# Will this change to a Trainium2 kernel pass its check?

The kernel runs 3 model parts in a row (f5, fnetb, gmlpl) on the 8 cores of one Trainium2 chip. It is written with Tile and Bass and kept as a source tree under src/, which a build step joins into one file. The check builds it, runs it in the instruction-level simulator with the race detector on, and compares the outputs with a reference. The source before the change passes.

## The change

~~~diff
--- a/src/common/consts.py
+++ b/src/common/consts.py
@@ -39,10 +39,11 @@
         token, index = (nc.inline_tensor(x, name=n) for x, n in zip(order(), ("order_f32", "index_f32")))
         return [(self.order[:, :], token[:, :]), (self.index[:, :], index[:].partition_broadcast(128))]
     def fill(self, nc, s):
-        self.ready = s.up("dve", nc.vector.tensor_copy(self.all[:, 0:EARLY], self.raw[:, :]))
-        self.filled = s.up("pool", nc.gpsimd.memset(self.minus_half[:, :], -0.5))
-        s.up("pool", nc.gpsimd.memset(self.ones[:, :], 1.0))
-        s.keep(self.raw[:, :], self.all[:, :], self.ones[:, :], self.minus_half[:, :], by="pe dve pool")
+        self.filled = s.up("pool", nc.gpsimd.memset(self.ones[:, :], 1.0))
+        s.up("pool", nc.gpsimd.memset(self.minus_half[:, :], -0.5))
+        s.up("pool", nc.gpsimd.tensor_copy(self.all[:, 0:EARLY], self.raw[:, :]))
+        s.keep(self.raw[:, :], self.ones[:, :], by="pe pool")
+        s.keep(self.all[:, :], self.minus_half[:, :], by="pool")
     def fill_rest(self, nc, s):
         s.up("pool", nc.gpsimd.tensor_copy(self.all[:, EARLY:], self.raw_rest[:, :]))
         s.keep(self.raw_rest[:, :], self.all[:, :], by="pool")
--- a/src/f5/attention.py
+++ b/src/f5/attention.py
@@ -71,21 +71,27 @@
 def attend(nc, arena, b, consts, early, s):
     at = Attention(nc, arena, b, consts, s, early.col("b_v"))
     ahead = iter([(n, i) for n in range(UNITS) for i in range(3)] + [None] * AHEAD)
-    for a in range(KT):
-        if a < AHEAD:
-            at.maximum(*next(ahead))
-        made = project.values(nc, arena, s, b, a)
-        if a == 1:
+    for a in range(AHEAD):
+        at.maximum(*next(ahead))
+        if a < 3:
+            made = project.values(nc, arena, s, b, a)
+        if a == 0:
             q = project.second_half(nc, arena, s, b, consts)
-        if a % 3 == 2:
-            at.line = project.keep_values(nc, arena, s, b, a // 3, made)
-    at.mixed = at.line
+        if a == 2:
+            at.mixed = project.keep_values(nc, arena, s, b, 0, made)
+        if a == 3:
+            at.row(0)
     for n in range(UNITS):
-        at.row(n)
         for i in range(3):
+            if n < UNITS - 1 and i == 2:
+                at.row(n + 1)
             at.weight(n, 2 * i)
             at.weight(n, 2 * i + 1)
-            if (n, i) == (1, 2):
+            if n == 0:
+                made = project.values(nc, arena, s, b, 3 + i, at.mixed)
+            if (n, i) == (0, 2):
+                at.mixed = project.keep_values(nc, arena, s, b, 1, made)
+            if (n, i) == (1, 1):
                 s.wait(nc.tensor, at.line)
                 mod = modulate.total(nc, s, b, consts, arena.bank(7, modulate.FAR, at=384), b.far, modulate.NEAR, early.col("b_mod", modulate.NEAR, modulate.FAR))
                 at.line = modulate.turn(nc, s, b, consts, arena.bank(7, 128, rows=48), mod)
--- a/src/f5/config.py
+++ b/src/f5/config.py
@@ -5,6 +5,6 @@
 EPS = 1e-6
 SCALE = 0.125
 PER_CORE = D // CORES
-WARM_MOD, WARM_MIX, WARM_NORM = 4, 18, 9
+WARM_MIX, WARM_NORM = 18, 9
 WARM_STEP = 5
 
--- a/src/f5/front.py
+++ b/src/f5/front.py
@@ -5,11 +5,11 @@
 def near(nc, arena, s, b, consts):
     consts.fill(nc, s)
     out = arena.bank(0, modulate.NEAR, at=SPARE)
-    s.wait(nc.tensor, modulate.silu_cond(nc, s, b))
+    s.wait(nc.tensor, modulate.silu_cond(nc, s, b, consts, arena.bank16(1, 1, at=2 * SPARE)))
     mark = modulate.product(nc, s, b, b.w_near, modulate.NEAR, out)
-    modulate.rows(nc, s, consts, out, b.near_part, arena.bank(1, 128, rows=modulate.NEAR, at=SPARE), b.near_rows, mark)
-    s.keep(b.w_near[:, :], b.silu16[:, :], by="pe act")
-    s.keep(b.cond[:, :], b.half[:, :], b.silu[:, :], b.near_rows[:, :], by="act")
+    modulate.rows(nc, s, consts, b.near_part, arena.bank(1, 128, rows=modulate.NEAR, at=SPARE), b.near_rows, modulate.copy(nc, s, out, b.near_part, mark))
+    s.keep(b.w_near[:, :], b.silu16[:, :], b.cond[:, :], by="pe act")
+    s.keep(b.half[:, :], b.silu[:, :], b.near_rows[:, :], by="act")
     s.keep(b.near_part[:, :], *arena.banks(0), by="pe act")
 def run(nc, arena, s, b, consts, early):
     turned = early.transpose(nc, s, arena.bank16(0, early.n, at=2 * SPARE + 32), consts)
@@ -17,28 +17,31 @@
     first.stats(0)
     first.stats_by_act(1)
     early.copy(nc, s, turned)
-    s.wait(nc.tensor, early.ready)
     first.stats(2)
-    first.scale(2, "pool")
+    spread = rope.spread(nc, s, b)
     first.scale_by_act(0)
     first.stats(3)
     first.finish(1)
-    spread = rope.spread(nc, s, b)
     first.stats_by_act(4)
     first.stats(5)
-    first.scale(1, "dve")
-    first.scale(3, "dve")
+    first.scale_by_act(2)
+    first.scale(1)
+    first.scale(3)
     modulate.add_one(nc, s, early)
     first.finish(4)
-    first.scale(5, "dve")
-    first.scale(4, "dve")
-    for a, n in ((2, 2), (0, 6), (1, 0), (3, 0), (5, 0)):
+    first.scale(5)
+    first.scale(4)
+    s.wait(nc.tensor, early.ready)
+    for a, n in ((0, 14), (1, 2), (3, 2), (5, 2), (2, 0)):
         first.turn(a)
         if n:
             warm(nc, arena, consts, 0, n, cols=128, at=SPARE)
-    first.turn(4)
+    mod = modulate.total(nc, s, b, consts, arena.bank(1, modulate.NEAR, at=SPARE), b.near, 0, early.col("b_mod", 0, modulate.NEAR))
+    first.turn(4, {1: mod})
     rope.turn(nc, arena, s, b, consts, spread)
     first.keep()
-    s.keep(early.rows[:, :], early.cols[:, :], by="pe act pool")
-    s.keep(consts.all[:, :], *arena.banks(*range(8)), by="pe act")
+    s.at(mod, b.mod[:, :])
+    s.keep(b.near[:, :, :], consts.raw[:, :], by="pe")
+    s.keep(early.rows[:, :], early.cols[:, :], by="pe act dve pool")
+    s.keep(consts.all[:, :], *arena.banks(*range(8)), by="pe act dve")
 
--- a/src/f5/ln1.py
+++ b/src/f5/ln1.py
@@ -25,21 +25,21 @@
         s.wait(nc.vector, self.squares)
         s.wait(nc.gpsimd, s.up("dve", nc.vector.tensor_scalar(var, var, 1.0 / D, EPS, ALU.mult, ALU.add)))
         self.known[a] = s.up("pool", nc.gpsimd.tensor_tensor(b.rstd6[:, a, :], var, self.consts.minus_half[:, :], ALU.pow))
-    def scale(self, a, line):
-        s, b = self.s, self.b
-        engine, (shift, op) = {"dve": self.nc.vector, "pool": self.nc.gpsimd}[line], self.shift[a]
-        s.wait(engine, self.known[a])
-        self.ready[a] = s.up(line, engine.tensor_scalar(b.x[a], b.x[a], shift, b.rstd6[:, a, :], op, ALU.mult))
+    def scale(self, a):
+        nc, s, b, (shift, op) = self.nc, self.s, self.b, self.shift[a]
+        s.wait(nc.vector, self.known[a])
+        self.ready[a] = s.up("dve", nc.vector.tensor_scalar(b.x[a], b.x[a], shift, b.rstd6[:, a, :], op, ALU.mult))
     def scale_by_act(self, a):
         nc, s, b = self.nc, self.s, self.b
         bias = b.nbias6[:, a, :]
         s.wait(nc.vector, self.known[a])
         s.wait(nc.scalar, s.up("dve", nc.vector.tensor_scalar(bias, self.shift[a][0], -1.0, b.rstd6[:, a, :], ALU.mult, ALU.mult)))
         self.ready[a] = s.up("act", nc.scalar.activation(b.x[a], b.x[a], ACTF.Identity, bias=bias, scale=b.rstd6[:, a, :]))
-    def turn(self, a):
+    def turn(self, a, busy={}):
         nc, s, b = self.nc, self.s, self.b
         s.wait(nc.tensor, self.ready[a])
-        for k in range(KD):
+        for k in sorted(range(KD), key=lambda k: k in busy):
+            s.wait(nc.tensor, busy.get(k))
             out = self.arena.bank16(k, 128, at=a * 128)
             last = nc.tensor.transpose(out, b.x[a][:, k * 128 : (k + 1) * 128], self.consts.eye)
         return s.up("pe", last)
--- a/src/f5/loads.py
+++ b/src/f5/loads.py
@@ -5,16 +5,20 @@
     rows = [256 * (2 - a // 2) + 128 * (a % 2) for a in range(6)]
     x = [(dst, chunks(ins["f5_x"][first : first + 128, :])) for first, dst in zip(rows, b.x.all())]
     w_mod = ins["f5_w_mod"]
-    stream.load([(b.cond[:, :], ins["f5_cond"].rearrange("o p -> p o"))], nc.scalar)
-    stream.load([(b.w_near[:, :], w_mod[:, 0 : 2 * D]), x[0]])
+    part = lambda dst, first, n: [(dst[:, m * D : (m + 1) * D], w_mod[:, (first + m) * D : (first + m + 1) * D]) for m in range(n)]
+    stream.load([(b.cond[:, :], ins["f5_cond"])], nc.scalar)
+    stream.together(part(b.w_near, 0, 2))
+    stream.load(consts.early(nc), nc.scalar)
+    stream.load([x[0]])
     stream.load([x[1]], nc.scalar)
-    stream.load([*consts.early(nc), x[2]])
+    stream.load([x[2]])
     stream.together([early.load(name, ins["f5_" + name]) for name in ("b_mod", "b_q", "b_k", "b_v")], nc.scalar)
     stream.load(x[3:])
     stream.together([(b.cs[:, i, :, :], chunks(ins["f5_" + n])) for i, n in enumerate(("cos", "sin"))])
     stream.load([(dst[:, :, :], chunks(ins["f5_w_" + n])) for n, dst in (("k", b.wk), ("q", b.wq))])
     stream.load(consts.next())
-    stream.load([(b.w_far[:, :], w_mod[:, 2 * D :]), (b.wv[:, :, :], chunks(ins["f5_w_v"]))])
+    stream.together(part(b.w_far, 2, 4))
+    stream.load([(b.wv[:, :, :], chunks(ins["f5_w_v"]))])
     names = [(f"{v}_a{i}", f"fnetb_{v}_a{i}") for i in (0, 1) for v in "gb"] + [("g_g", "gmlpl_g_a0"), ("g_b", "gmlpl_b_a0")]
     names += [("b_up", "f5_b_up"), ("b_up0", "fnetb_b_m0up"), ("b_up1", "fnetb_b_m1up")]
     stream.together([cols.load(name, ins[src]) for name, src in names])
--- a/src/f5/modulate.py
+++ b/src/f5/modulate.py
@@ -3,17 +3,21 @@
 ALU, ACTF = mybir.AluOpType, mybir.ActivationFunctionType
 NEAR, FAR = 2 * KD, 4 * KD
 ROWS = 16
-def silu_cond(nc, s, b):
-    s.up("act", nc.scalar.activation(b.silu[:, :], b.cond[:, :], ACTF.Tanh, scale=0.5))
-    s.wait(nc.scalar, s.up("act", nc.scalar.activation(b.half[:, :], b.cond[:, :], ACTF.Identity, scale=0.5)))
+def silu_cond(nc, s, b, consts, out):
+    s.wait(nc.tensor, consts.filled)
+    s.wait(nc.scalar, s.up("pe", nc.tensor.transpose(out, b.cond[:, :], consts.ones[0:1, 0:1])))
+    s.up("act", nc.scalar.activation(b.silu[:, :], out, ACTF.Tanh, scale=0.5))
+    s.wait(nc.scalar, s.up("act", nc.scalar.activation(b.half[:, :], out, ACTF.Identity, scale=0.5)))
     return s.up("act", nc.scalar.activation(b.silu16[:, :], b.silu[:, :], ACTF.Identity, bias=b.half[:, :], scale=b.half[:, :]))
 def product(nc, s, b, w, n, out):
     for j in range(n):
         last = nc.tensor.matmul(out[:, j : j + 1], w[:, j * 128 : (j + 1) * 128], b.silu16[:, :], start=True, stop=True)
     return s.up("pe", last)
-def rows(nc, s, consts, out, part, turned, dst, mark):
+def copy(nc, s, out, part, mark):
     s.wait(nc.scalar, mark)
-    s.wait(nc.tensor, s.up("act", nc.scalar.copy(part[:, :], out)))
+    return s.up("act", nc.scalar.copy(part[:, :], out))
+def rows(nc, s, consts, part, turned, dst, copied):
+    s.wait(nc.tensor, copied)
     s.wait(nc.scalar, s.up("pe", nc.tensor.transpose(turned, part[:, :], consts.eye32)))
     return s.up("act", nc.scalar.copy(dst[:, :], turned))
 def add_one(nc, s, early):
--- a/src/f5/plan.py
+++ b/src/f5/plan.py
@@ -31,7 +31,7 @@
             stats6=([128, KT, 2, 6], F32), mv6=([128, KT, 2], F32), rstd6=([128, KT, 1], F32), nbias6=([128, KT, 1], F32))
         lay(Region(zones["fnet"][0] + 4096, 3072), cos2=([128, KT, 128], BF16), sin2=([128, KT, 128], BF16))
         lay(Region(zones["f5"][0] + 6 * 1024, 1024), near_rows=([16, 128], F32), far_rows=([32, 128], F32))
-        lay(Region(*zones["f5"]), cs=([128, 2, KT, 32], BF16), cosT=([128, T], BF16), sinT=([128, T], BF16), near_part=([128, 16], F32), far_part=([128, 32], F32), cond=([128, 1], BF16), half=([128, 1], F32),
+        lay(Region(*zones["f5"]), cs=([128, 2, KT, 32], BF16), cosT=([128, T], BF16), sinT=([128, T], BF16), near_part=([128, 16], F32), far_part=([128, 32], F32), cond=([1, 128], BF16), half=([128, 1], F32),
             x_own=([OWN, D], BF16), gates=([OWN, 2, D], F32),
             nbias=([128, 3, 1], F32), mod=([128, 48], F32), modT=([48, 128], F32),
             silu=([128, 1], F32), silu16=([128, 1], BF16), stats=([128, 3, 2, 6], F32), mv=([128, 3, 2], F32),
--- a/src/f5/project.py
+++ b/src/f5/project.py
@@ -6,6 +6,7 @@
 HALF = T // 2
 BY_ACT = (1, 4, 6)
 QUERY, KEY = 0, 1
+Q_FIRST = 5
 def hidden(nc, arena, s, b):
     mod, marks = b.mod, []
     for k in range(KD):
@@ -16,9 +17,9 @@
         else:
             marks.append(s.up("dve", nc.vector.tensor_scalar(dst, src, scale, shift, ALU.mult, ALU.add)))
     return marks, {bank: rope.take(nc, arena, s, b, bank, marks[bank]) for bank in range(2, 8)}
-def accumulate(nc, arena, s, b, part, marks, free):
+def accumulate(nc, arena, s, b, part, chunks, marks, free=()):
     done = []
-    for k in range(KD):
+    for k in chunks:
         s.wait(nc.tensor, marks[k], *(free if k == 0 else ()))
         for h in range(2):
             out = arena.bank((2, 0)[part] + h, HALF)
@@ -55,40 +56,39 @@
     return filled
 def run(nc, arena, s, b, early, consts, stream):
     filled = prepare(nc, s, b)
-    ready = modulate.total(nc, s, b, consts, arena.bank(1, modulate.NEAR, at=384), b.near, 0, early.col("b_mod", 0, modulate.NEAR))
-    s.wait(nc.vector, ready)
+    marks, taken = hidden(nc, arena, s, b)
     stream.step(nc.vector)
-    s.wait(nc.scalar, ready)
-    marks, taken = hidden(nc, arena, s, b)
-    k_done = accumulate(nc, arena, s, b, KEY, marks, marks[0:2])
-    q_done = accumulate(nc, arena, s, b, QUERY, marks, (taken[2], taken[3]))
+    k_done = accumulate(nc, arena, s, b, KEY, range(KD), marks, marks[0:2])
+    accumulate(nc, arena, s, b, QUERY, range(0, Q_FIRST), marks, (taken[2], taken[3]))
     s.wait(nc.vector, *taken.values())
     k = angled(nc, s, b, early, KEY, halves(arena.psum[0][:, :]), halves, k_done[1])
+    turned = [rotate(nc, arena, s, b, consts, KEY, h, 4 + h, k, taken[4], taken[5]) for h in range(2)]
+    q_done = accumulate(nc, arena, s, b, QUERY, range(Q_FIRST, KD), marks)
     q = [angled(nc, s, b, early, QUERY, arena.bank(2 + h, HALF), half(h), q_done[h]) for h in range(2)]
-    turned = [rotate(nc, arena, s, b, consts, KEY, h, 4 + h, k, taken[4], taken[5]) for h in range(2)]
     far = arena.bank(6, modulate.FAR)
     made = modulate.product(nc, s, b, b.w_far, modulate.FAR, far)
     first = rotate(nc, arena, s, b, consts, QUERY, 0, 7, q[0])
-    k0 = operand(nc, s, b, KEY, 0, halves(arena.psum[2][:, :]), halves, turned[1])
+    k0, k1 = (operand(nc, s, b, KEY, head, halves(arena.psum[2][:, :]), halves, turned[1]) for head in range(2))
+    copied = modulate.copy(nc, s, far, b.far_part, made)
     q0 = operand(nc, s, b, QUERY, 0, arena.bank(7, HALF), half(0), first)
-    k1 = operand(nc, s, b, KEY, 1, halves(arena.psum[2][:, :]), halves, turned[1])
+    sent = modulate.rows(nc, s, consts, b.far_part, arena.bank(6, 128, rows=modulate.FAR, at=128), b.far_rows, copied)
     q1 = operand(nc, s, b, QUERY, 1, arena.bank(7, HALF), half(0), first)
-    sent = modulate.rows(nc, s, consts, far, b.far_part, arena.bank(6, 128, rows=modulate.FAR, at=128), b.far_rows, made)
     for mark, tensors in ((filled, (b.v[:, :, :, :], b.q0[:, :], b.q1[:, :], b.k0[:, :], b.k1[:, :])), (k0, (b.k0[:, :],)), (k1, (b.k1[:, :], *arena.banks(4))),
                           (q0, (b.q0[:, :],)), (q1, (b.q1[:, :],)), (q[1][1], (b.cosT[:, :], b.sinT[:, :], b.qcos[:, :], b.qsin[:, :], early.cols[:, :], *arena.banks(0, 2))),
                           (turned[1], (b.kcos[:, :], b.ksin[:, :])), (marks[7], (b.hT[:, :, :], b.mod[:, :])), (marks[6], (b.hT[:, :, :], b.mod[:, :])),
                           (taken[7], (b.cosT[:, :], b.sinT[:, :])), (q_done[1], (b.hT[:, :, :], b.wq[:, :, :], b.wk[:, :, :])),
-                          (first, (b.qcos[:, :], b.qsin[:, :])), (made, (b.w_far[:, :], b.silu16[:, :])), (sent, (b.far_rows[:, :], b.far_part[:, :], *arena.banks(6)))):
+                          (first, (b.qcos[:, :], b.qsin[:, :])), (made, (b.w_far[:, :], b.silu16[:, :])), (sent, (b.far_rows[:, :], b.far_part[:, :], *arena.banks(6))),
+                          (q1, arena.banks(6))):
         s.at(mark, *tensors)
-    s.keep(b.near[:, :, :], consts.raw[:, :], consts.all[:, :], by="pe")
-def values(nc, arena, s, b, a):
-    g, i = a // 3, a % 3
+    s.keep(consts.raw[:, :], consts.all[:, :], by="pe")
+def values(nc, arena, s, b, a, free=None):
+    s.wait(nc.tensor, free)
     for k in range(KD):
-        last = nc.tensor.matmul(arena.bank(6 + g, 128, at=i * 128), b.hT[:, k, a * 128 : (a + 1) * 128], b.wv[:, k, :], start=k == 0, stop=k == KD - 1)
+        last = nc.tensor.matmul(arena.bank(6, 128, at=a % 3 * 128), b.hT[:, k, a * 128 : (a + 1) * 128], b.wv[:, k, :], start=k == 0, stop=k == KD - 1)
     return s.up("pe", last)
 def keep_values(nc, arena, s, b, g, mark):
     dst = b.v[:, 3 * g : 3 * g + 3, :, 0:E]
-    src = arena.bank(6 + g, 384).rearrange("p (i h e) -> p i h e", i=3, h=2)
+    src = arena.bank(6, 384).rearrange("p (i h e) -> p i h e", i=3, h=2)
     s.wait(nc.scalar, mark)
     return s.up("act", nc.scalar.copy(dst, src))
 def second_half(nc, arena, s, b, consts):
--- a/src/f5/stages.py
+++ b/src/f5/stages.py
@@ -1,7 +1,7 @@
 from src.common.exchange import gather_halves, open_to, scatter_columns, share_tokens, to_first, to_sibling
 from src.common.warm import keep_warm
 from src.f5 import attention, front, modulate, project, tail
-from src.f5.config import D, WARM_MIX, WARM_MOD
+from src.f5.config import D, WARM_MIX
 from src.f5.loads import first_loads, own_rows
 from src.fnetb import loads, tables, vectors
 from src.outputs import y0_move
@@ -15,7 +15,6 @@
         gather_halves(cc, b.near, b.near_rows[:, :])
         with sections.open("front", "pe act dve pool") as s:
             front.run(nc, arena, s, b, consts, early)
-        keep_warm(nc, arena, sections, consts, 0, WARM_MOD, cols=128, at=384)
         with sections.open("consts", "pool") as s:
             consts.fill_rest(nc, s)
     with open_to(tc, b.mixR[:, :, :], b.far[:, :, :], sems=2) as cc:
~~~

## Review

The diff changes the order and the waits of the transposes called from src/f5/front.py. What do the lines of src/f5/ln1.py, which the diff edits at turn and scale, show about which banks the transposes write and what they wait for?

~~~text
$ cat -n src/f5/ln1.py | sed -n '1,60p'
1	from src.common.norm import ACTF, ALU, Norm
2	from src.f5.config import D, EPS, KD, KT
3	class FirstNorm:
4	    def __init__(self, nc, arena, s, b, consts):
5	        self.nc, self.arena, self.s, self.b, self.consts = nc, arena, s, b, consts
6	        self.known, self.ready, self.shift, self.squares = [None] * KT, [None] * KT, [None] * KT, None
7	    def stats(self, a):
8	        nc, s, b = self.nc, self.s, self.b
9	        norm = Norm(nc, s, EPS, b.stats6[:, a, :, :], b.mv6[:, a, :], b.rstd6[:, a, :], self.consts.minus_half[:, :])
10	        for j in range(2):
11	            norm.part(j, b.x[a][:, j * 512 : (j + 1) * 512])
12	        norm.finish()
13	        self.known[a], self.shift[a] = norm.ready, (b.mv6[:, a, 0:1], ALU.subtract)
14	    def stats_by_act(self, a):
15	        nc, s, b = self.nc, self.s, self.b
16	        total, minus = b.mv6[:, a, 0:1], b.nbias6[:, a, :]
17	        s.wait(nc.scalar, self.squares)
18	        s.wait(nc.scalar, s.up("act", nc.scalar.activation(b.junk[:, :], b.x[a], ACTF.Identity, accum_out=total)))
19	        s.wait(nc.scalar, s.up("act", nc.scalar.activation(minus, total, ACTF.Identity, scale=-1.0 / D)))
20	        self.squares = s.up("act", nc.scalar.activation(b.junk[:, :], b.x[a], ACTF.Square, bias=minus, accum_out=b.mv6[:, a, 1:2]))
21	        self.shift[a] = (minus, ALU.add)
22	    def finish(self, a):
23	        nc, s, b = self.nc, self.s, self.b
24	        var = b.mv6[:, a, 1:2]
25	        s.wait(nc.vector, self.squares)
26	        s.wait(nc.gpsimd, s.up("dve", nc.vector.tensor_scalar(var, var, 1.0 / D, EPS, ALU.mult, ALU.add)))
27	        self.known[a] = s.up("pool", nc.gpsimd.tensor_tensor(b.rstd6[:, a, :], var, self.consts.minus_half[:, :], ALU.pow))
28	    def scale(self, a, line):
29	        s, b = self.s, self.b
30	        engine, (shift, op) = {"dve": self.nc.vector, "pool": self.nc.gpsimd}[line], self.shift[a]
31	        s.wait(engine, self.known[a])
32	        self.ready[a] = s.up(line, engine.tensor_scalar(b.x[a], b.x[a], shift, b.rstd6[:, a, :], op, ALU.mult))
33	    def scale_by_act(self, a):
34	        nc, s, b = self.nc, self.s, self.b
35	        bias = b.nbias6[:, a, :]
36	        s.wait(nc.vector, self.known[a])
37	        s.wait(nc.scalar, s.up("dve", nc.vector.tensor_scalar(bias, self.shift[a][0], -1.0, b.rstd6[:, a, :], ALU.mult, ALU.mult)))
38	        self.ready[a] = s.up("act", nc.scalar.activation(b.x[a], b.x[a], ACTF.Identity, bias=bias, scale=b.rstd6[:, a, :]))
39	    def turn(self, a):
40	        nc, s, b = self.nc, self.s, self.b
41	        s.wait(nc.tensor, self.ready[a])
42	        for k in range(KD):
43	            out = self.arena.bank16(k, 128, at=a * 128)
44	            last = nc.tensor.transpose(out, b.x[a][:, k * 128 : (k + 1) * 128], self.consts.eye)
45	        return s.up("pe", last)
46	    def keep(self):
47	        b = self.b
48	        self.s.keep(*b.x.all(), b.junk[:, :], b.stats6[:, :, :, :], b.mv6[:, :, :], b.rstd6[:, :, :], b.nbias6[:, :, :], self.consts.minus_half[:, :], by="pe act dve pool")
~~~

The lines show turn writing tile a at 16-bit column a * 128 of bank k, one bank per k, after ready[a]. The diff gives turn(4) a wait on mod, which modulate.total makes in bank 1. What does modulate.total in src/f5/modulate.py wait for, and which engines touch its bank?

~~~text
$ cat -n src/f5/modulate.py | sed -n '1,60p'
1	from concourse import mybir
2	from src.f5.config import KD
3	ALU, ACTF = mybir.AluOpType, mybir.ActivationFunctionType
4	NEAR, FAR = 2 * KD, 4 * KD
5	ROWS = 16
6	def silu_cond(nc, s, b):
7	    s.up("act", nc.scalar.activation(b.silu[:, :], b.cond[:, :], ACTF.Tanh, scale=0.5))
8	    s.wait(nc.scalar, s.up("act", nc.scalar.activation(b.half[:, :], b.cond[:, :], ACTF.Identity, scale=0.5)))
9	    return s.up("act", nc.scalar.activation(b.silu16[:, :], b.silu[:, :], ACTF.Identity, bias=b.half[:, :], scale=b.half[:, :]))
10	def product(nc, s, b, w, n, out):
11	    for j in range(n):
12	        last = nc.tensor.matmul(out[:, j : j + 1], w[:, j * 128 : (j + 1) * 128], b.silu16[:, :], start=True, stop=True)
13	    return s.up("pe", last)
14	def rows(nc, s, consts, out, part, turned, dst, mark):
15	    s.wait(nc.scalar, mark)
16	    s.wait(nc.tensor, s.up("act", nc.scalar.copy(part[:, :], out)))
17	    s.wait(nc.scalar, s.up("pe", nc.tensor.transpose(turned, part[:, :], consts.eye32)))
18	    return s.up("act", nc.scalar.copy(dst[:, :], turned))
19	def add_one(nc, s, early):
20	    s.wait(nc.gpsimd, early.ready)
21	    for m in (1, 4):
22	        col = early.col("b_mod", 8 * m, KD)
23	        last = nc.gpsimd.tensor_scalar_add(col, col, 1.0)
24	    s.up("pool", last)
25	def total(nc, s, b, consts, out, every, first, bias):
26	    n = every.shape[1]
27	    for u in range(n):
28	        last = nc.tensor.matmul(out[:, ROWS * u : ROWS * (u + 1)], every[:, u, :], consts.stack32, start=True, stop=True)
29	    s.wait(nc.vector, s.up("pe", last))
30	    return s.up("dve", nc.vector.tensor_tensor(b.mod[:, first : first + ROWS * n], out, bias, ALU.add))
31	def turn(nc, s, b, consts, out, mark):
32	    s.wait(nc.tensor, mark)
33	    s.wait(nc.scalar, s.up("pe", nc.tensor.transpose(out, b.mod[:, :], consts.eye32)))
34	    s.keep(b.mod[:, :], consts.raw[:, :], by="pe dve")
35	    return s.up("act", nc.scalar.copy(b.modT[:, :], out), b.modT[:, :])
36	def gates(nc, b, scratch):
37	    nc.sync.dma_start(out=scratch[:, :], in_=b.modT[:, :])
38	    for i, m in enumerate((2, 5)):
39	        row = scratch[8 * m : 8 * m + 8, :].rearrange("k p -> (k p)")
40	        nc.sync.dma_start(out=b.gates[:, i, :], in_=row.partition_broadcast(b.gates.shape[0]))
~~~

The diff changes arena.bank and arena.bank16 offsets, waits by marks s.up and s.at, and the keep lists. Where in src are bank16, the up, at, keep and wait methods, SPARE, and the Arena class defined?

~~~text
$ grep -rnE 'def (bank16|bank|banks|up|at|keep|wait|step|load|together|next|open|gather_halves|row|maximum|keep_warm|warm|spread|take|total)\(|^SPARE|SPARE =|^class ' src
src/gmlpl/plan.py:3:class Buffers:
src/common/norm.py:3:class Norm:
src/common/warm.py:1:def warm(nc, arena, consts, bank, n, cols=400, at=0):
src/common/warm.py:6:def keep_warm(nc, arena, sections, consts, bank, n, **where):
src/common/warm.py:12:class Pulse:
src/common/section.py:3:class Section:
src/common/section.py:6:    def up(self, line, ins, *final):
src/common/section.py:14:    def wait(self, engine, *marks):
src/common/section.py:18:    def at(self, mark, *tensors):
src/common/section.py:20:    def keep(self, *tensors, by):
src/common/section.py:30:class Sections:
src/common/section.py:35:    def open(self, name, lines):
src/common/arena.py:9:class Region:
src/common/arena.py:12:    def take(self, shape, dtype):
src/common/arena.py:17:class Arena:
src/common/arena.py:26:    def bank(self, b, cols=BANK, rows=128, at=0):
src/common/arena.py:29:    def bank16(self, b, cols=2 * BANK, rows=128, at=0):
src/common/arena.py:32:    def banks(self, *numbers):
src/common/stream.py:2:class Stream:
src/common/stream.py:7:    def load(self, loads, queue=None):
src/common/stream.py:14:    def together(self, loads, queue=None):
src/common/stream.py:21:    def step(self, engine):
src/common/consts.py:18:class Consts:
src/common/consts.py:36:    def next(self):
src/common/columns.py:2:class Columns:
src/common/columns.py:10:    def load(self, name, vector):
src/common/pieces.py:3:class Rows:
src/common/pieces.py:15:class Cols:
src/common/pieces.py:20:    def at(self, k, first, last):
src/common/exchange.py:17:def gather_halves(cc, every, mine, slot=0, block=False):
src/fnetb/plan.py:4:class Buffers:
src/fnetb/vectors.py:3:def load(f, ins, i):
src/fnetb/vectors.py:6:def spread(nc, arena, s, f, consts):
src/fnetb/ffn.py:5:def up(nc, arena, s, f, cols, i, marks):
src/build.py:43:class Module:
src/build.py:158:def load(name):
src/f5/front.py:4:SPARE = 384
src/f5/modulate.py:25:def total(nc, s, b, consts, out, every, first, bias):
src/f5/rope.py:12:def spread(nc, s, b):
src/f5/rope.py:27:def take(nc, arena, s, b, bank, free=None):
(47 lines in all)
~~~

The lines show total writing one bank by PE, waiting DVE on that PE mark only, and reading early.col of b_mod, while add_one changes two slices of b_mod on Pool with no mark returned. What do the up, wait, at and keep lines of src/common/section.py, named by the grep, show about how marks order engines?

~~~text
$ cat -n src/common/section.py | sed -n '1,70p'
1	from contextlib import contextmanager
2	LINES = ("pe", "act", "dve", "pool", "dma")
3	class Section:
4	    def __init__(self, sems):
5	        self.sems, self.count, self.done, self.kept = sems, dict.fromkeys(sems, 0), {}, []
6	    def up(self, line, ins, *final):
7	        step = 16 if line == "dma" else 1
8	        self.count[line] += step
9	        ins.then_inc(self.sems[line], step)
10	        mark = (self.sems[line], self.count[line])
11	        if final:
12	            self.done.setdefault(mark, []).extend(final)
13	        return mark
14	    def wait(self, engine, *marks):
15	        for mark in marks:
16	            if mark is not None:
17	                engine.wait_ge(*mark)
18	    def at(self, mark, *tensors):
19	        self.done.setdefault(mark, []).extend(tensors)
20	    def keep(self, *tensors, by):
21	        self.kept.append((tensors, by))
22	    def close(self):
23	        for line, n in self.count.items():
24	            if n:
25	                self.done.setdefault((self.sems[line], n), [])
26	        for tensors, by in self.kept:
27	            for line in by.split():
28	                if self.count[line]:
29	                    self.done[(self.sems[line], self.count[line])].extend(tensors)
30	class Sections:
31	    def __init__(self, tc):
32	        self.tc, self.turn = tc, dict.fromkeys(LINES, 0)
33	        self.sems = {line: [tc.alloc_semaphore(f"{line}_{i}") for i in range(2)] for line in LINES}
34	    @contextmanager
35	    def open(self, name, lines):
36	        sems = {}
37	        for line in lines.split():
38	            sems[line] = self.sems[line][self.turn[line] % 2]
39	            self.turn[line] += 1
40	        s = Section(sems)
41	        with self.tc.tile_critical(name=name, done=s.done):
42	            yield s
43	            s.close()
~~~

The grep placed Arena.bank at line 26 of src/common/arena.py and SPARE = 384 at line 4 of src/f5/front.py. What bytes of a PSUM bank do bank and bank16 give for the offsets that the diff uses, and how does Region.take place a tile such as cond?

~~~text
$ cat -n src/common/arena.py | sed -n '1,45p'
1	from concourse import mybir
2	F32, BF16 = mybir.dt.float32, mybir.dt.bfloat16
3	BANK = 512
4	def nbytes(shape, dtype):
5	    n = 4 if dtype == F32 else 2
6	    for s in shape[1:]:
7	        n *= s
8	    return (n + 31) // 32 * 32
9	class Region:
10	    def __init__(self, at, size):
11	        self.at, self.end, self.next = at, at + size, at
12	    def take(self, shape, dtype):
13	        at = self.next
14	        self.next += nbytes(shape, dtype)
15	        assert self.next <= self.end, f"region overflows by {self.next - self.end} bytes"
16	        return at
17	class Arena:
18	    def __init__(self, nc, size):
19	        self.nc = nc
20	        block = nc.alloc_sbuf_tensor("arena", [128, size], mybir.dt.uint8)
21	        self.base, self.size = nc.lookup_mloc(block).addr, size
22	        self.psum = [nc.alloc_psum_tensor(f"banks{i}", [128, 2 * BANK], F32) for i in range(4)]
23	    def place(self, name, at, shape, dtype=BF16):
24	        assert 0 <= at and at + nbytes(shape, dtype) <= self.size, (name, at)
25	        return self.nc.alloc_sbuf_tensor_at(name, list(shape), dtype, offset=self.base + at)
26	    def bank(self, b, cols=BANK, rows=128, at=0):
27	        at += (b % 2) * BANK
28	        return self.psum[b // 2][:rows, at : at + cols]
29	    def bank16(self, b, cols=2 * BANK, rows=128, at=0):
30	        at += (b % 2) * 2 * BANK
31	        return self.psum[b // 2][:, :].bitcast(BF16)[:rows, at : at + cols]
32	    def banks(self, *numbers):
33	        return [self.psum[i][:, :] for i in sorted({b // 2 for b in numbers})]
~~~

The diff also rewrites attend in src/f5/attention.py: values go to bank 6 in both groups, and row and weight change order. Which banks do maximum, row and weight write, and which marks guard them?

~~~text
$ cat -n src/f5/attention.py | sed -n '1,80p'
1	from concourse import mybir
2	from src.f5 import modulate, project
3	from src.f5.config import E, KT, SCALE, T
4	ALU, ACTF, AX = mybir.AluOpType, mybir.ActivationFunctionType, mybir.AxisListType
5	HALF = T // 2
6	UNITS = 4
7	AHEAD = 5
8	class Attention:
9	    def __init__(self, nc, arena, b, consts, s, bias):
10	        self.nc, self.arena, self.b, self.consts, self.s, self.bias = nc, arena, b, consts, s, bias
11	        self.top, self.spent, self.made, self.eaten = [], [], [], []
12	        self.line = self.mixed = None
13	    def operands(self, n):
14	        b, h = self.b, n % 2
15	        return ((b.q0, b.k0), (b.q1, b.k1))[h] + ((E, 0)[h],)
16	    def maximum(self, n, i):
17	        nc, s, b, (q, k, _) = self.nc, self.s, self.b, self.operands(n)
18	        m, a = len(self.top), 3 * (n // 2) + i
19	        out = self.arena.bank(2 * (m % 2), T)
20	        if m >= 2:
21	            s.wait(nc.tensor, self.top[m - 2])
22	        for at, size in ((0, 512), (512, 256)):
23	            last = nc.tensor.matmul(out[:, at : at + size], q[:, a * 128 : (a + 1) * 128], k[:, at : at + size], start=True, stop=True)
24	        s.wait(nc.vector, s.up("pe", last))
25	        self.top.append(s.up("dve", nc.vector.tensor_reduce(b.negmax16[:, m : m + 1], out, AX.X, ALU.max, negate=True)))
26	    def row(self, n):
27	        nc, s, b, (q, _, row) = self.nc, self.s, self.b, self.operands(n)
28	        line = self.arena.bank(7, HALF)[row : row + 1, :]
29	        s.wait(nc.tensor, self.line)
30	        s.wait(nc.tensor, self.top[3 * n + 2])
31	        for i in range(3):
32	            last = nc.tensor.matmul(line[:, i * 128 : (i + 1) * 128], b.negmax16[:, 3 * n + i : 3 * n + i + 1], self.consts.eye, start=True, stop=True)
33	        s.wait(nc.scalar, s.up("pe", last))
34	        half = n // 2
35	        self.line = s.up("act", nc.scalar.copy(q[row : row + 1, half * HALF : (half + 1) * HALF], line))
36	    def weight(self, n, a):
37	        nc, s, b, (q, k, _) = self.nc, self.s, self.b, self.operands(n)
38	        w, half = len(self.spent), n // 2
39	        out = self.arena.bank(4 + w % 2, HALF)
40	        if a == 0:
41	            s.wait(nc.tensor, self.line)
42	        if w >= 2:
43	            s.wait(nc.tensor, self.spent[w - 2])
44	        s.wait(nc.scalar, s.up("pe", nc.tensor.matmul(out, k[:, a * 128 : (a + 1) * 128], q[:, half * HALF : (half + 1) * HALF], start=True, stop=True)))
45	        if a == 0 and n >= 2:
46	            s.wait(nc.scalar, self.eaten[n - 2])
47	        self.spent.append(s.up("act", nc.scalar.activation(b.pT[:, n % 2, a, :], out, ACTF.Exp, scale=SCALE)))
48	    def mix(self, n, i):
49	        nc, s, b, h, half = self.nc, self.s, self.b, n % 2, n // 2
50	        out = self.arena.bank(6, 3 * (E + 1))
51	        if i == 0:
52	            s.wait(nc.tensor, self.spent[6 * n + 5], self.mixed)
53	        for a in range(KT):
54	            last = nc.tensor.matmul(out[:, i * (E + 1) : (i + 1) * (E + 1)], b.pT[:, n % 2, a, i * 128 : (i + 1) * 128], b.v[:, a, h, :], start=a == 0, stop=a == KT - 1)
55	        if i < 2:
56	            return
57	        self.eaten.append(s.up("pe", last))
58	        o = out.rearrange("p (i e) -> p i e", i=3)
59	        s.wait(nc.vector, self.eaten[n])
60	        s.wait(nc.vector, s.up("dve", nc.vector.reciprocal(b.rsum[:, :, :], o[:, :, E : E + 1])))
61	        dst = b.mix[:, 3 * half : 3 * half + 3, h * E : (h + 1) * E]
62	        self.mixed = s.up("dve", nc.vector.tensor_tensor(dst, o[:, :, 0:E], b.rsum[:, :, :].broadcast_to([128, 3, E]), ALU.mult))
63	    def turn(self, half):
64	        nc, s, b = self.nc, self.s, self.b
65	        out = self.arena.bank16(7, HALF)
66	        s.wait(nc.tensor, self.mixed, self.line)
67	        for i in range(3):
68	            last = nc.tensor.transpose(out[:, i * 128 : (i + 1) * 128], b.mix[:, 3 * half + i, :], self.consts.eye)
69	        s.wait(nc.vector, s.up("pe", last))
70	        self.line = s.up("dve", nc.vector.tensor_scalar_add(b.mixT[:, half * HALF : (half + 1) * HALF], out, self.bias))
71	def attend(nc, arena, b, consts, early, s):
72	    at = Attention(nc, arena, b, consts, s, early.col("b_v"))
73	    ahead = iter([(n, i) for n in range(UNITS) for i in range(3)] + [None] * AHEAD)
74	    for a in range(KT):
75	        if a < AHEAD:
76	            at.maximum(*next(ahead))
77	        made = project.values(nc, arena, s, b, a)
78	        if a == 1:
79	            q = project.second_half(nc, arena, s, b, consts)
80	        if a % 3 == 2:
~~~

The lines show marks are counts on one semaphore per engine and section, bank n even or odd sharing one psum tile, and cond placed at a 32-byte granule. Row waits for top[3n+2] and mix for mixed. In src/f5/attention.py, does the loop create top[5] before row(1), and mix(0) after the second keep_values?

~~~text
$ cat -n src/f5/attention.py | sed -n '80,125p'
80	        if a % 3 == 2:
81	            at.line = project.keep_values(nc, arena, s, b, a // 3, made)
82	    at.mixed = at.line
83	    for n in range(UNITS):
84	        at.row(n)
85	        for i in range(3):
86	            at.weight(n, 2 * i)
87	            at.weight(n, 2 * i + 1)
88	            if (n, i) == (1, 2):
89	                s.wait(nc.tensor, at.line)
90	                mod = modulate.total(nc, s, b, consts, arena.bank(7, modulate.FAR, at=384), b.far, modulate.NEAR, early.col("b_mod", modulate.NEAR, modulate.FAR))
91	                at.line = modulate.turn(nc, s, b, consts, arena.bank(7, 128, rows=48), mod)
92	            if n:
93	                at.mix(n - 1, i)
94	            maximum = next(ahead)
95	            if maximum:
96	                s.wait(nc.tensor, *(q if maximum == (2, 0) else ()))
97	                at.maximum(*maximum)
98	    at.turn(0)
99	    for i in range(3):
100	        at.mix(UNITS - 1, i)
101	    at.turn(1)
102	    s.keep(b.q0[:, :], b.q1[:, :], b.k0[:, :], b.k1[:, :], b.v[:, :, :, :], b.pT[:, :, :, :], b.mix[:, :, :], b.mixT[:, :], b.negmax16[:, :], b.rsum[:, :, :],
103	           early.cols[:, :], consts.all[:, :], *arena.banks(*range(8)), by="pe act dve")
104	    s.keep(b.hT[:, :, :], b.wv[:, :, :], b.far[:, :, :], by="pe")
~~~

The diff moves the copy into consts.all from DVE to Pool, changes the mark filled to the memset of ones, and drops ready. Which lines of src wait for ready, and which read eye, ones or minus_half?

~~~text
$ grep -rnE 'consts\.(ready|filled)|early\.ready|self\.(ready|filled|all|raw|eye|eye32|stack32|ones|minus_half)\b.*=|consts\.(eye|eye32|stack32|ones|minus_half|all|raw)\b|b\.cond|EARLY|PSUM_ROW' src
src/gmlpl/norm.py:6:    norm = Norm(nc, s, EPS, g.stats[0:ROWS, :, :], g.mv[0:ROWS, :], g.rstd[0:ROWS, :], consts.minus_half[0:ROWS, :])
src/gmlpl/norm.py:16:    s.keep(g.xcat[:, :], g.stats[:, :, :], g.mv[:, :], g.rstd[:, :], consts.minus_half[:, :], by="dve pool")
src/gmlpl/total.py:4:        pick = consts.eye[0:ROWS, 16 * u : 16 * u + 16]
src/gmlpl/total.py:8:            nc.tensor.matmul(out, consts.ones[:, 0:16], g.bout[:, at], start=True, stop=False)
src/gmlpl/total.py:19:    s.keep(g.bout[:, :], g.xcat[:, :], g.recv[0][:, :], g.recv[1][:, :], consts.all[:, :], consts.ones[:, :], *arena.banks(*range(4)), by="pe act dve")
src/gmlpl/tables.py:20:            ins = nc.tensor.transpose(out[:, at : at + 128], g.wp_turn[:, u, v * 128 : (v + 1) * 128], consts.eye)
src/gmlpl/tables.py:23:    s.keep(g.wp_turn[:, :, :], g.wpT[:, :, :], consts.all[:, :], *arena.banks(bank), by="pe act")
src/gmlpl/project.py:10:                last = nc.tensor.transpose(arena.bank16(pair, 128, at=c * T + u * 128), g.xall[:, u, k * 128 : (k + 1) * 128], consts.eye)
src/gmlpl/project.py:29:        s.wait(nc.scalar, s.up("pe", nc.tensor.matmul(out, consts.ones[:, :], g.bv[:, :], start=False, stop=True)))
src/gmlpl/project.py:48:    s.keep(g.xall[:, :, :], g.hT[:, :, :], g.w_v[:, :, :], g.w_u[:, :, :], g.bv[:, :], own.cols[:, :], g.v[:, :, :], g.uT[:, :, :], cols.cols[:, :], consts.all[:, :],
src/gmlpl/project.py:49:           consts.ones[:, :], *arena.banks(*range(8)), by="pe act dve")
src/gmlpl/gate.py:8:        nc.tensor.matmul(out, consts.ones[:, :], g.bpos[:, :], start=True, stop=False)
src/gmlpl/gate.py:15:    power = s.up("pool", nc.gpsimd.tensor_tensor(g.vrstd[:, :, :], g.vmv[:, :, 1:2], consts.minus_half[:, :].unsqueeze(1).broadcast_to([128, KT, 1]), ALU.pow))
src/gmlpl/gate.py:50:           consts.all[:, :], consts.ones[:, :], *arena.banks(*range(8)), by="pe act dve")
src/gmlpl/gate.py:51:    s.keep(g.vall[:, :, :], g.vmv[:, :, :], g.vrstd[:, :, :], consts.minus_half[:, :], by="act dve pool")
src/common/norm.py:6:        self.parts, self.mv, self.rstd, self.minus_half = parts, mv, rstd, minus_half
src/common/norm.py:14:        self.ready = s.up("pool", nc.gpsimd.tensor_tensor(self.rstd, mv[:, 1:2], self.minus_half, ALU.pow))
src/common/warm.py:4:        last = nc.tensor.matmul(out, consts.eye, consts.all[:, 0:cols], start=True, stop=True)
src/common/warm.py:11:        s.keep(consts.all[:, :], *arena.banks(bank), by="pe")
src/common/warm.py:21:        self.s.keep(self.consts.all[:, :], *self.arena.banks(self.bank), by="pe")
src/common/consts.py:4:WIDTH, EARLY = 400, 144
src/common/consts.py:21:        self.raw = arena.place("eye32", at([128, EARLY], F32), [128, EARLY], F32)
src/common/consts.py:22:        self.raw_rest = arena.place("tables32", at([128, WIDTH - EARLY], F32), [128, WIDTH - EARLY], F32)
src/common/consts.py:23:        self.all = arena.place("tables", at([128, WIDTH], BF16), [128, WIDTH], BF16)
src/common/consts.py:24:        self.ones = arena.place("ones", at([128, 128], BF16), [128, 128], BF16)
src/common/consts.py:27:        self.minus_half = arena.place("minus_half", at([128, 1], F32), [128, 1], F32)
src/common/consts.py:28:        self.eye = self.all[:, 0:128]
src/common/consts.py:32:        self.eye32, self.stack32 = self.raw[:, 0:128], self.raw[:, 128:144]
src/common/consts.py:34:        eye, self.rest = nc.inline_tensor(tables()[:, :EARLY].copy(), name="eye_f32"), nc.inline_tensor(tables()[:, EARLY:].copy(), name="tables_f32")
src/common/consts.py:42:        self.ready = s.up("dve", nc.vector.tensor_copy(self.all[:, 0:EARLY], self.raw[:, :]))
src/common/consts.py:43:        self.filled = s.up("pool", nc.gpsimd.memset(self.minus_half[:, :], -0.5))
src/common/consts.py:45:        s.keep(self.raw[:, :], self.all[:, :], self.ones[:, :], self.minus_half[:, :], by="pe dve pool")
src/common/consts.py:47:        s.up("pool", nc.gpsimd.tensor_copy(self.all[:, EARLY:], self.raw_rest[:, :]))
src/common/consts.py:48:        s.keep(self.raw_rest[:, :], self.all[:, :], by="pool")
src/common/columns.py:15:        return s.up("pe", nc.tensor.transpose(out, self.rows[:, :], consts.eye[0 : self.n, 0 : self.n]))
src/common/columns.py:18:        self.ready = s.up("act", nc.scalar.copy(self.cols[:, :], self.out))
src/fnetb/norm1.py:14:            last = nc.tensor.transpose(out[:, c * MINE : (c + 1) * MINE], f.zn[:, k * 128 : (k + 1) * 128], consts.eye)
src/fnetb/layer.py:11:    norm = Norm(nc, s, EPS, f.stats[:, :, :], f.mv[:, :], f.rstd[:, :], consts.minus_half[:, :])
src/fnetb/layer.py:20:    s.keep(f.xT[:, :, :], *f.up[i].all(), *f.down[i].all(), f.hT[:, :, :], cols.cols[:, :], consts.all[:, :], *arena.banks(*range(8)), by="pe act dve")
src/fnetb/layer.py:22:           f.mixr[0][:, :], f.mixr[1][:, :], consts.minus_half[:, :], by="act dve pool")
(78 lines in all)
~~~

The diff interleaves accumulate, rotate, operand and modulate.rows in src/f5/project.py, on banks 0 to 7. Which engine and bank does each of those functions touch, and which mark does each wait for?

~~~text
$ cat -n src/f5/project.py | sed -n '9,88p'
9	def hidden(nc, arena, s, b):
10	    mod, marks = b.mod, []
11	    for k in range(KD):
12	        dst, src = by_position(b.hT[:, k, :]), by_row(arena.bank16(k, T))
13	        shift, scale = mod[:, k : k + 1], mod[:, 8 + k : 9 + k]
14	        if k in BY_ACT:
15	            marks.append(s.up("act", nc.scalar.activation(dst, src, ACTF.Identity, bias=shift, scale=scale)))
16	        else:
17	            marks.append(s.up("dve", nc.vector.tensor_scalar(dst, src, scale, shift, ALU.mult, ALU.add)))
18	    return marks, {bank: rope.take(nc, arena, s, b, bank, marks[bank]) for bank in range(2, 8)}
19	def accumulate(nc, arena, s, b, part, marks, free):
20	    done = []
21	    for k in range(KD):
22	        s.wait(nc.tensor, marks[k], *(free if k == 0 else ()))
23	        for h in range(2):
24	            out = arena.bank((2, 0)[part] + h, HALF)
25	            ins = nc.tensor.matmul(out, (b.wq, b.wk)[part][:, k, :], b.hT[:, k, h * HALF : (h + 1) * HALF], start=k == 0, stop=k == KD - 1)
26	            if k == KD - 1:
27	                done.append(s.up("pe", ins))
28	    return done
29	def halves(x):
30	    return x.rearrange("p (h c) -> p h c", h=2)[:, :, 0:HALF]
31	def angled(nc, s, b, early, part, src, view, mark):
32	    bias, marks = early.col(("b_q", "b_k")[part]), []
33	    s.wait(nc.vector, mark)
34	    for dst, table in zip(((b.qcos, b.qsin), (b.kcos, b.ksin))[part], (b.cosT, b.sinT)):
35	        marks.append(s.up("dve", nc.vector.scalar_tensor_tensor(view(dst[:, :]), src, bias, view(table[:, :]), ALU.add, ALU.mult)))
36	    return marks
37	def rotate(nc, arena, s, b, consts, part, h, bank, marks, *free):
38	    out, at = arena.bank(bank, HALF), slice(h * HALF, (h + 1) * HALF)
39	    cosine, sine = ((b.qcos, b.qsin), (b.kcos, b.ksin))[part]
40	    s.wait(nc.tensor, *marks, *free)
41	    nc.tensor.matmul(out, consts.eye, cosine[:, at], start=True, stop=False)
42	    return s.up("pe", nc.tensor.matmul(out, consts.swap, sine[:, at], start=False, stop=True))
43	def operand(nc, s, b, part, head, src, view, mark):
44	    rows = slice(E * head, E * head + E)
45	    s.wait(nc.scalar, mark)
46	    return s.up("act", nc.scalar.copy(view(((b.q0, b.q1), (b.k0, b.k1))[part][head][rows, :]), src[rows]))
47	def half(h):
48	    return lambda x: x[:, h * HALF : (h + 1) * HALF]
49	def prepare(nc, s, b):
50	    fills = ((b.k0[E:, :], 0.0), (b.k0[E : E + 1, :], 1.0), (b.q0[E:, :], 0.0), (b.k1[0:E, :], 0.0), (b.k1[0:1, :], 1.0),
51	             (b.q1[0:E, :], 0.0), (b.v[:, :, :, E : E + 1], 1.0))
52	    for dst, value in fills:
53	        filled = s.up("pool", nc.gpsimd.memset(dst, value))
54	        s.wait(nc.gpsimd, filled)
55	    return filled
56	def run(nc, arena, s, b, early, consts, stream):
57	    filled = prepare(nc, s, b)
58	    ready = modulate.total(nc, s, b, consts, arena.bank(1, modulate.NEAR, at=384), b.near, 0, early.col("b_mod", 0, modulate.NEAR))
59	    s.wait(nc.vector, ready)
60	    stream.step(nc.vector)
61	    s.wait(nc.scalar, ready)
62	    marks, taken = hidden(nc, arena, s, b)
63	    k_done = accumulate(nc, arena, s, b, KEY, marks, marks[0:2])
64	    q_done = accumulate(nc, arena, s, b, QUERY, marks, (taken[2], taken[3]))
65	    s.wait(nc.vector, *taken.values())
66	    k = angled(nc, s, b, early, KEY, halves(arena.psum[0][:, :]), halves, k_done[1])
67	    q = [angled(nc, s, b, early, QUERY, arena.bank(2 + h, HALF), half(h), q_done[h]) for h in range(2)]
68	    turned = [rotate(nc, arena, s, b, consts, KEY, h, 4 + h, k, taken[4], taken[5]) for h in range(2)]
69	    far = arena.bank(6, modulate.FAR)
70	    made = modulate.product(nc, s, b, b.w_far, modulate.FAR, far)
71	    first = rotate(nc, arena, s, b, consts, QUERY, 0, 7, q[0])
72	    k0 = operand(nc, s, b, KEY, 0, halves(arena.psum[2][:, :]), halves, turned[1])
73	    q0 = operand(nc, s, b, QUERY, 0, arena.bank(7, HALF), half(0), first)
74	    k1 = operand(nc, s, b, KEY, 1, halves(arena.psum[2][:, :]), halves, turned[1])
75	    q1 = operand(nc, s, b, QUERY, 1, arena.bank(7, HALF), half(0), first)
76	    sent = modulate.rows(nc, s, consts, far, b.far_part, arena.bank(6, 128, rows=modulate.FAR, at=128), b.far_rows, made)
77	    for mark, tensors in ((filled, (b.v[:, :, :, :], b.q0[:, :], b.q1[:, :], b.k0[:, :], b.k1[:, :])), (k0, (b.k0[:, :],)), (k1, (b.k1[:, :], *arena.banks(4))),
78	                          (q0, (b.q0[:, :],)), (q1, (b.q1[:, :],)), (q[1][1], (b.cosT[:, :], b.sinT[:, :], b.qcos[:, :], b.qsin[:, :], early.cols[:, :], *arena.banks(0, 2))),
79	                          (turned[1], (b.kcos[:, :], b.ksin[:, :])), (marks[7], (b.hT[:, :, :], b.mod[:, :])), (marks[6], (b.hT[:, :, :], b.mod[:, :])),
80	                          (taken[7], (b.cosT[:, :], b.sinT[:, :])), (q_done[1], (b.hT[:, :, :], b.wq[:, :, :], b.wk[:, :, :])),
81	                          (first, (b.qcos[:, :], b.qsin[:, :])), (made, (b.w_far[:, :], b.silu16[:, :])), (sent, (b.far_rows[:, :], b.far_part[:, :], *arena.banks(6)))):
82	        s.at(mark, *tensors)
83	    s.keep(b.near[:, :, :], consts.raw[:, :], consts.all[:, :], by="pe")
84	def values(nc, arena, s, b, a):
85	    g, i = a // 3, a % 3
86	    for k in range(KD):
87	        last = nc.tensor.matmul(arena.bank(6 + g, 128, at=i * 128), b.hT[:, k, a * 128 : (a + 1) * 128], b.wv[:, k, :], start=k == 0, stop=k == KD - 1)
88	    return s.up("pe", last)
~~~

The loop makes top[5] at the end of pass (0, 0), before row(1); mix(0, 0) follows the second keep_values; the 40 lines printed of 78 show no reader of consts.ready. Hazards: wider cond shifting x_own onto near_rows, total in front, bank 6 and 7 reuse, engine order. Where does plan.py place cond, x_own, near_rows and mod?

~~~text
$ cat -n src/f5/plan.py | sed -n '1,60p'
1	from src.common.arena import BF16, F32, Region
2	from src.common.pieces import Cols, Rows
3	from src.f5.config import D, E, FF, KD, KF, KT, OWN, T
4	class Buffers:
5	    def __init__(self, arena, zones):
6	        def lay(region, **tensors):
7	            for name, (shape, dtype) in tensors.items():
8	                setattr(self, name, arena.place("f5_" + name, region.take(shape, dtype), shape, dtype))
9	        def rest(region):
10	            return Region(region.next, region.end - region.next)
11	        region = Region(*zones["ffn"])
12	        self.w_up = Cols(arena, region, "f5_w_up", [128, KD, FF], 4)
13	        self.w_down = Rows(arena, region, "f5_w_down", [128, KF, D], 4)
14	        self.w_o = Rows(arena, Region(*zones["proj"]), "f5_w_o", [128, KD, D], 2)
15	        front = Region(*zones["front"])
16	        lay(front, wq=([128, KD, 128], BF16), wk=([128, KD, 128], BF16), wv=([128, KD, 128], BF16), hT=([128, KD, T], BF16))
17	        region = rest(front)
18	        self.x = Rows(arena, region, "f5_x", [128, KT, D], KT)
19	        lay(region, w_near=([128, 2 * D], BF16), w_far=([128, 4 * D], BF16))
20	        lay(rest(front), qcos=([128, T], BF16), kcos=([128, T], BF16), qsin=([128, T], BF16), ksin=([128, T], BF16),
21	            q0=([128, T], BF16), q1=([128, T], BF16), k0=([128, T], BF16), k1=([128, T], BF16),
22	            v=([128, KT, 2, E + 1], BF16), pT=([128, 2, KT, T // 2], BF16),
23	            mix=([128, KT, 128], BF16), mixT=([128, T], BF16), mixR=([128, KD, OWN], BF16))
24	        lay(rest(front), hidT=([128, KF, OWN], BF16), y=([OWN, 768], BF16), y_rest=([OWN, 256], BF16))
25	        lay(Region(*zones["front"]), rows=([128, 2 * D], BF16), x1=([OWN, D], F32), xn1=([OWN, D], BF16), h2T=([128, KD, OWN], BF16))
26	        lay(Region(*zones["f5"]), y0=([32, 8, 768], BF16))
27	        lay(Region(zones["fnet"][0] + 46 * 1024, 8 * 1024), y0_half=([64, 8, 384], BF16))
28	        lay(Region(*zones["front"]), y0_rest=([OWN, 8, 256], BF16))
29	        lay(Region(zones["front"][0] + 42 * 1024, 2048), junk=([128, D], BF16))
30	        lay(Region(zones["front"][0] + 47 * 1024, 2048), near=([128, 1, 128], F32), far=([128, 2, 128], F32),
31	            stats6=([128, KT, 2, 6], F32), mv6=([128, KT, 2], F32), rstd6=([128, KT, 1], F32), nbias6=([128, KT, 1], F32))
32	        lay(Region(zones["fnet"][0] + 4096, 3072), cos2=([128, KT, 128], BF16), sin2=([128, KT, 128], BF16))
33	        lay(Region(zones["f5"][0] + 6 * 1024, 1024), near_rows=([16, 128], F32), far_rows=([32, 128], F32))
34	        lay(Region(*zones["f5"]), cs=([128, 2, KT, 32], BF16), cosT=([128, T], BF16), sinT=([128, T], BF16), near_part=([128, 16], F32), far_part=([128, 32], F32), cond=([128, 1], BF16), half=([128, 1], F32),
35	            x_own=([OWN, D], BF16), gates=([OWN, 2, D], F32),
36	            nbias=([128, 3, 1], F32), mod=([128, 48], F32), modT=([48, 128], F32),
37	            silu=([128, 1], F32), silu16=([128, 1], BF16), stats=([128, 3, 2, 6], F32), mv=([128, 3, 2], F32),
38	            rstd=([128, 3, 1], F32), negmax16=([128, 2 * KT], BF16), rsum=([128, 3, 1], F32))
~~~

The diff drops the keep_warm section of src/f5/stages.py and places b.near inside the front section. Where in that file do the own_rows load, near gather and front section stand relative to each other, and does any line there use consts.ready?

~~~text
$ cat -n src/f5/stages.py | sed -n '1,50p'
1	from src.common.exchange import gather_halves, open_to, scatter_columns, share_tokens, to_first, to_sibling
2	from src.common.warm import keep_warm
3	from src.f5 import attention, front, modulate, project, tail
4	from src.f5.config import D, WARM_MIX, WARM_MOD
5	from src.f5.loads import first_loads, own_rows
6	from src.fnetb import loads, tables, vectors
7	from src.outputs import y0_move
8	def run(k):
9	    nc, tc, arena, sections, stream, consts, ins = k.nc, k.tc, k.arena, k.sections, k.stream, k.consts, k.ins
10	    b, f, early, cols, weights, scratch = k.b, k.f, k.early, k.cols, k.weights, k.scratch
11	    first_loads(nc, stream, b, early, cols, consts, ins)
12	    with open_to(tc, b.near[:, :, :]) as cc:
13	        with sections.open("near", "pe act dve pool") as s:
14	            front.near(nc, arena, s, b, consts)
15	        gather_halves(cc, b.near, b.near_rows[:, :])
16	        with sections.open("front", "pe act dve pool") as s:
17	            front.run(nc, arena, s, b, consts, early)
18	        keep_warm(nc, arena, sections, consts, 0, WARM_MOD, cols=128, at=384)
19	        with sections.open("consts", "pool") as s:
20	            consts.fill_rest(nc, s)
21	    with open_to(tc, b.mixR[:, :, :], b.far[:, :, :], sems=2) as cc:
22	        stream.hold()
23	        stream.load(b.w_o.loads(ins["f5_w_o"]) + b.w_up.loads(ins["f5_w_up"]) + b.w_down.loads(ins["f5_w_down"]) + weights[0][:2])
24	        with sections.open("project", "pe act dve pool") as s:
25	            project.run(nc, arena, s, b, early, consts, stream)
26	        gather_halves(cc, b.far, b.far_rows[:, :], 1)
27	        nc.gpsimd.memset(b.rows[:, :], 0.0)
28	        stream.together([(b.rows[0:1, n * D : (n + 1) * D], ins[w].unsqueeze(0)) for n, w in enumerate(("f5_b_o", "f5_b_down"))])
29	        me = nc.sync.partition_id()
30	        stream.together(own_rows(b, ins, me))
31	        with sections.open("attention", "pe act dve pool") as s:
32	            attention.attend(nc, arena, b, consts, early, s)
33	        modulate.gates(nc, b, scratch)
34	        stream.together(loads.token_tables(f, ins, me, 2 * (me // 2) + (me + 1) % 2))
35	        stream.hold()
36	        stream.load(weights[0][2:])
37	        scatter_columns(cc, b.mixR, b.mixT)
38	    with sections.open("permute", "pool") as s:
39	        tables.permute(nc, s, f)
40	    with sections.open("columns", "pe act") as s:
41	        cols.turn(nc, s, arena.bank16(2, cols.n), consts)
42	        s.keep(consts.all[:, :], *arena.banks(2), by="pe act")
43	    keep_warm(nc, arena, sections, consts, 4, WARM_MIX)
44	    with open_to(tc, f.x0[:, :, :], f.xp[64:, :], b.y0_half[:, :, :], sems=5) as cc:
45	        with sections.open("tail", "pe act dve pool") as s:
46	            tail.run(nc, arena, s, b, consts, cols, stream)
47	        nc.gpsimd.memset(f.rows[:, :], 0.0)
48	        stream.together(vectors.load(f, ins, 0))
49	        with sections.open("vectors0", "pe act dve") as s:
50	            tables.turn(nc, arena, s, f, consts, 6)
~~~

near is written between its section and front; x_own would then span f5 bytes 4320 to 6368, over near_rows from 6144, and is loaded after the far gather. plan.py shows no zone size; stages.py has no consts.ready. What size has zone f5, and how does gather_halves order the arrival of near?

~~~text
$ grep -rnE 'zones *=|ZONES|[(, ]f5=|["'"'"']f5["'"'"'] *:|\("f5",|slot|yield|tile_critical|every|def hold|def step|early\.n\b' src
src/outputs.py:4:def y0_move(every, mine):
src/outputs.py:5:    return [(lambda r: every[:, r, :], mine)]
src/schedule.py:17:ZONES = dict(ffn=(0, 64 * K), fnet=(64 * K, 54 * K), proj=(118 * K, 16 * K), front=(134 * K, 49 * K), f5=(183 * K, 15 * K + 512), small=(198 * K + 512, 512), const=(199 * K, 5 * K), ct=(204 * K, 2 * K), act=(158 * K, 25 * K))
src/schedule.py:23:    const = Region(*ZONES["const"])
src/schedule.py:29:    b = Buffers(arena, ZONES)
src/schedule.py:30:    f = FnetBuffers(arena, ZONES)
src/schedule.py:31:    g = GmlpBuffers(arena, ZONES, 36 * K)
src/common/section.py:41:        with self.tc.tile_critical(name=name, done=s.done):
src/common/section.py:42:            yield s
src/common/stream.py:11:            with self.tc.tile_critical(name=f"load_{self.n}", done={(sem, 16): [dst.tensor.ap()]}):
src/common/stream.py:17:        with self.tc.tile_critical(name=f"load_{self.n}", done={(sem, 16 * len(loads)): list(whole.values())}):
src/common/stream.py:21:    def step(self, engine):
src/common/stream.py:24:    def hold(self, ahead=1):
src/common/stream.py:25:        with self.tc.tile_critical(name=f"hold_{self.steps + ahead}", done={}):
src/common/exchange.py:9:        yield cc
src/common/exchange.py:10:def broadcast(cc, every, mine, slot=0, block=False, **pattern):
src/common/exchange.py:11:    inc = cc.remote_dma_broadcast_einops(every, mine, remote_sem=cc.sems[slot], **pattern)
src/common/exchange.py:12:    cc.wait_inc(cc.sems[slot], inc, acquire=[every], block_collective=block)
src/common/exchange.py:13:def gather_columns(cc, every, mine, slot=0):
src/common/exchange.py:14:    broadcast(cc, every[:, :, :], mine[:, :], slot, repeat="R p f -> S p R f")
src/common/exchange.py:15:def scatter_columns(cc, every, mine, slot=0):
src/common/exchange.py:16:    broadcast(cc, every[:, :, :], mine[:, :], slot, rearrange="R p (S a) -> S p R a")
src/common/exchange.py:17:def gather_halves(cc, every, mine, slot=0, block=False):
src/common/exchange.py:18:    broadcast(cc, every[:, :, :], mine, slot, block, repeat="R (u q) f -> S (R q) u f", sizes={"q": 16})
src/common/exchange.py:19:def scatter_rows(cc, recv, part, slot=0):
src/common/exchange.py:20:    broadcast(cc, recv, part, slot, rearrange="R (S q) f -> S (R q) f")
src/common/exchange.py:24:def fused(cc, peer, moves, slot, local):
src/common/exchange.py:27:        dst = bass.Dst(out, rid=peer.peer_routing_id, pnc=peer.peer_pid, write_sem=cc.sems[slot].sem)
src/common/exchange.py:38:def to_first(tc, cc, moves, slot=0):
src/common/exchange.py:41:        inc = fused(cc, get_cc_xor_peer_info(arm.logical, rank), [(every(rank), mine) for every, mine in moves], slot, slot + 1)
src/common/exchange.py:42:        cc.wait_inc(cc.sems[slot + 1], inc, acquire_for_writing=[mine for _, mine in moves])
src/common/exchange.py:46:            cc.wait_inc(cc.sems[slot], total, acquire=[every(r) for r in range(8) for every, _ in moves])
src/common/exchange.py:47:def share_tokens(tc, cc, x, mine, slot=0, block=False):
src/common/exchange.py:55:            dst = bass.Dst(x[64 * (c % 2) : 64 * (c % 2) + 64, c // 2, :], rid=peer.peer_routing_id, pnc=peer.peer_pid, write_sem=cc.sems[slot].sem)
src/common/exchange.py:58:    cc.wait_inc(cc.sems[slot], 16, acquire=[x[:, :, :]], block_collective=block)
src/f5/front.py:15:    turned = early.transpose(nc, s, arena.bank16(0, early.n, at=2 * SPARE + 32), consts)
src/f5/modulate.py:25:def total(nc, s, b, consts, out, every, first, bias):
src/f5/modulate.py:26:    n = every.shape[1]
src/f5/modulate.py:28:        last = nc.tensor.matmul(out[:, ROWS * u : ROWS * (u + 1)], every[:, u, :], consts.stack32, start=True, stop=True)
~~~

Zone f5 holds 15872 bytes (15 * 1024 + 512), and gather_halves waits with acquire on near. The widened layout ends at 15648, so it fits. Whether Tile orders the near_rows send before the x_own load, the rope moves and the step order were not read and stay open. Does the changed kernel pass?

## Verdict

1. Change: modulate.total moves into front, cond becomes a row, fill moves to Pool, and values, projections and loads are reordered.
2. Bank 1: total writes from f32 column 384 (byte 1536); turn(4) writes bytes 1024 to 1280. A section boundary separated DVE's read from PE's transposes; now turn(4) takes bank 1 last, after mod. Closed.
3. b_mod: add_one (Pool) and total (DVE) share front. finish(4) issues its Pool power after add_one, and scale(4) makes DVE wait for known[4] before total. PE waits for early.ready. Closed, given in-order completion.
4. b.near: gather_halves waits with acquire on near; likely front waits for it. s.at(mod, b.mod) covers mod.
5. Memory: cond grows from 32 to 256 bytes; the layout ends at 15648 of 15872. x_own spans 4320 to 6368, over near_rows from 6144. Its load follows both gathers in program order, and Tile likely tracks the overlap. Open.
6. Bank 6: values(3 to 5) wait for keep_values(0); mix(0, 0) waits for keep_values(1). Row(1), row(2) and row(3) find top[5], top[8] and top[11] made. Closed.
7. Project: rotate KEY waits for angled k, behind all taken marks; rows waits for copied. Closed.
8. Open: rope.spread, rope.turn, second_half's banks, Stream.step. The shared bank 1 weighs most and is guarded, so the kernel likely passes.

Forecast: passes.

## The check

~~~text
tile_stack_f5_fnetb_gmlpl.py: 47 modules, 1569 lines
Relative error of output 0 in the simulator: 2.421e-03
Relative error of output 1 in the simulator: 4.587e-03
Relative error of output 2 in the simulator: 6.136e-03
1 passed
~~~

## What the pass rests on

The check passed with the changed kernel. The guard chosen is the wait for mod ahead of bank 1 in turn(4) of src/f5/front.py, where total and the transposes use separate bytes. Do docs say that PE writes and another engine's reads of one PSUM bank conflict?

~~~text
$ grep -rnE '[Ss]ame (PSUM )?bank|bank (conflict|collision|race)|PSUM.*(race|conflict|collision|fatal)|psum.*(race|conflict|collision)' docs
(library or docs, not printed)
~~~

The library may hold the rule in its checks too. Do lines of lib/concourse name a PSUM bank conflict between an engine that reads and PE that writes, and under which error name?

~~~text
$ grep -rnE '[Ss]ame (PSUM )?bank|bank.?(conflict|collision|race|overlap)|RaceCondition|psum.*(race|conflict|collision)' lib/concourse
(library or docs, not printed)
~~~

docs/trainium-docs/memories/02-psum.md says unordered accesses of two engines to one bank and quadrant conflict whatever their bytes, and race_detector.pyi names PsumBankConflict, a RaceCondition. The patch drops the argument {1: mod} of turn(4): the wait for mod goes, and so does the place of bank 1 as the last one visited. Does the race detector report bank 1?

In src/f5/front.py, first.turn(4, {1: mod}) makes PE visit bank 1 last and wait for mod, the mark of DVE's tensor_tensor in modulate.total that reads bank 1 at f32 column 384. The five other turns stand ahead of total on PE, so this wait alone separates that read from PE's transpose of tile 4 into bank 1 in the front section. Without it, PE can write at byte 1024 of the bank while DVE reads from byte 1536. The bytes differ, but the bank rule should make the race detector raise PsumBankConflict.

~~~diff
--- a/src/f5/front.py
+++ b/src/f5/front.py
@@ -37,7 +37,7 @@
         if n:
             warm(nc, arena, consts, 0, n, cols=128, at=SPARE)
     mod = modulate.total(nc, s, b, consts, arena.bank(1, modulate.NEAR, at=SPARE), b.near, 0, early.col("b_mod", 0, modulate.NEAR))
-    first.turn(4, {1: mod})
+    first.turn(4)
     rope.turn(nc, arena, s, b, consts, spread)
     first.keep()
     s.at(mod, b.mod[:, :])
~~~

Likely a data race: the build should succeed, and the simulator should raise PsumBankConflict on bank 1 (tensor banks0) between PE's transpose of tile 4 and DVE's tensor_tensor in modulate.total.

~~~text
tile_stack_f5_fnetb_gmlpl.py: 47 modules, 1569 lines
E   concourse.bass_interp.WorkerRaceCondition: Worker process crashed during simulation: 2 (exit code 1), 3 (exit code 1), 5 (exit code 1), 7 (exit code 1), 8 (exit code 1)
E   Worker 2 raised bass_rust.PsumBankConflict: PSUM bank conflict (core 1): DVE READ(banks0) and the earlier PE WRITE(banks0) both use PSUM bank 1, partitions 0-31, and nothing orders them: the earlier instruction is PE instruction #82 and engine DVE is only synchronized with PE instructions through #80. Two engines may not access one 2048-byte PSUM bank within the same 32-partition quadrant at the same time, reads included and whether or not their bytes overlap (here partitions 0-127 on PE and 0-127 on DVE): the bank is one single-ported RAM per partition and the hardware does not arbitrate. On trn2 the NEFF runs to completion and NRT reports TRAINIUM_NC_ERROR_TYPE_PSUM_COLLISION (NRT_EXEC_COMPLETED_WITH_ERR, code 1004), a colliding read can return corrupted data and a colliding Activation or DVE write is mostly dropped; measured for every pairing of a PE write, an Activation read or write and a DVE read or write in one block, clean across quadrants and across banks. Order the two with a semaphore wait, or put them on different banks. (neuron-cc's scheduler fences such pairs, in a 
E   Prior Instruction I-549 :  PE Matmult out=[dt.bfloat16@banks0_set+1536:[[2048, 128], [1, 128]]] in=[dt.bfloat16@timed_kernel/tables_96_set:[[400, 128], [1, 128]], dt.bfloat16@timed_kernel/f5_x_4_125_set+128:[[1024, 128], [1, 128]]] start_tensor_calc=True stop_tensor_calc=True is_transpose=True tile_size=(128, 128) tile_position=(0, 0)  layer=timed_kernel
E   Current Instruction I-546 : DVE TensorTensor wait:S[pe_0]>=3 out=[dt.float32@timed_kernel/f5_mod_173_set:[[48, 128], [1, 16]]] in=[dt.float32@banks0_set+896:[[1024, 128], [1, 16]], dt.float32@timed_kernel/early_cols_102_set:[[51, 128], [1, 16]]] op=AluOpType.add  update:S[dve_1]++1 layer=timed_kernel
E   Prior WRITE AP: PhysicalAccessPattern(ap=[[2048, 128], [1, 128]], offset=1536, dtype=dt.bfloat16, dynamic_ap_info=None, memref='banks0', memsetref='banks0_set', shape_register=None, bass_ap=None)
E   Current READ AP: PhysicalAccessPattern(ap=[[1024, 128], [1, 16]], offset=896, dtype=dt.float32, dynamic_ap_info=None, memref='banks0', memsetref='banks0_set', shape_register=None, bass_ap=None)
E   Prior Instruction Traceback:
E     File "test_sim_stack_f5_fnetb_gmlpl.py", line 1161, in test_tile_stack_f5_fnetb_gmlpl
E       _rtest()
E     File "test_sim_stack_f5_fnetb_gmlpl.py", line 867, in test_tile_stack_f5_fnetb_gmlpl
E       _ret = tile_stack_f5_fnetb_gmlpl_kernel(tc, ins, outs)
E     File "src/main.py:16, in tile_stack_f5_fnetb_gmlpl_kernel
E       schedule__run(tc, ins, outs)
E     File "src/schedule.py:38, in schedule__run
E       me = f5_stages__run(k)
E     File "src/f5/stages.py:17, in f5_stages__run
E       f5_front__run(nc, arena, s, b, consts, early)
E     File "src/f5/front.py:40, in f5_front__run
E       first.turn(4)
E     File "src/f5/ln1.py:44, in turn
E       last = nc.tensor.transpose(out, b.x[a][:, k * 128 : (k + 1) * 128], self.consts.eye)
E   Current Instruction Traceback:
E     File "test_sim_stack_f5_fnetb_gmlpl.py", line 1161, in test_tile_stack_f5_fnetb_gmlpl
E       _rtest()
E     File "test_sim_stack_f5_fnetb_gmlpl.py", line 867, in test_tile_stack_f5_fnetb_gmlpl
E       _ret = tile_stack_f5_fnetb_gmlpl_kernel(tc, ins, outs)
E     File "src/main.py:16, in tile_stack_f5_fnetb_gmlpl_kernel
E       schedule__run(tc, ins, outs)
E     File "src/schedule.py:38, in schedule__run
E       me = f5_stages__run(k)
E     File "src/f5/stages.py:17, in f5_stages__run
E       f5_front__run(nc, arena, s, b, consts, early)
E     File "src/f5/front.py:39, in f5_front__run
E       mod = f5_modulate__total(nc, s, b, consts, arena.bank(1, f5_modulate__NEAR, at=f5_front__SPARE), b.near, 0, early.col("b_mod", 0, f5_modulate__NEAR))
E     File "src/f5/modulate.py:34, in f5_modulate__total
E       return s.up("dve", nc.vector.tensor_tensor(b.mod[:, first : first + f5_modulate__ROWS * n], out, bias, f5_modulate__ALU.add))
E   (The other workers' errors are in this exception's `raised`, and on stderr.)
1 failed
~~~

## Why

In src/f5/front.py the changed kernel calls modulate.total inside the front section: PE writes bank 1 at f32 column 384, and DVE's tensor_tensor reads it to make b.mod. Then first.turn(4, {1: mod}) makes PE visit bank 1 last and wait for mod. With that argument removed, worker 2 raised PsumBankConflict: nothing ordered PE's transpose of tile 4 into bank 1 and DVE's read, although their bytes differ. The patch took away the wait and the late place together; the runs do not separate them, nor do they isolate the Pool fill, the wider cond, the reuse of bank 6 or the load order. To carry away: with DVE's read in total ordered against PE's transposes into bank 1 the check passed, and with tile 4's transpose unordered against it the check failed.

Read before the verdict: src/f5/ln1.py:1-60, src/f5/modulate.py:1-60, src/common/section.py:1-70, src/common/arena.py:1-45, src/f5/attention.py:1-80, src/f5/attention.py:80-125, src/f5/project.py:9-88, src/f5/plan.py:1-60, src/f5/stages.py:1-50.
